# Will this change to a Trainium2 kernel pass its check?

The kernel runs 3 model parts in a row (mamba780, stable3, mt5d) on the 8 cores of one Trainium2 chip. It is written with Tile and Bass and kept as a source tree under src/, which a build step joins into one file. The check builds it, runs it in the instruction-level simulator with the race detector on, and compares the outputs with a reference. The source before the change passes.

## The change

~~~diff
--- a/src/mt5d/forward.py
+++ b/src/mt5d/forward.py
@@ -2,6 +2,7 @@
 from src.common.pipeline import accumulate, evacuate
 from src.mt5d import config as c
 Act, Alu = mybir.ActivationFunctionType, mybir.AluOpType
+GELU = Act.Gelu_apprx_tanh
 def hidden(g, p, at):
     nc, pe, act, dve = g.nc, g.pe, g.act, g.dve
     nc.tensor.wait_ge(dve.sem, at.xt)
@@ -21,7 +22,7 @@
         scaled = dve.up(nc.vector.tensor_tensor(out[:], ps, p.rb[:].unsqueeze(1).to_broadcast([128, c.HT, c.T]), Alu.mult))
         if out is p.gate:
             nc.scalar.wait_ge(dve.sem, scaled)
-            gelu = act.up(nc.scalar.activation(p.act[:], p.gate[:], Act.Gelu_apprx_tanh))
+            gelu = act.up(nc.scalar.activation(p.act[:], p.gate[:], GELU))
     nc.vector.wait_ge(act.sem, gelu)
     nc.vector.wait_ge(dve.sem, scaled)
     at.hid = dve.up(nc.vector.tensor_tensor(p.hid[:], p.act[:], p.up[:], Alu.mult))
--- a/src/schedule.py
+++ b/src/schedule.py
@@ -132,7 +132,6 @@
         t_norm.norm(g, t, at, t.x, 0)
         nc.sync.wait_ge(g.pe.sem, g.pe.n)
         t_load.out_weights(g, ins, "w_o", t.wo)
-        s_load.rest_weights(g, s, ins, at.pid)
         own_attention.projections(g, t, at)
         own_attention.scores(g, t, at)
         src.values()
@@ -144,6 +143,7 @@
     with g.section("cross attention"):
         halves = add_out.add_out(g, t, at, t.every1, t.wo, t.x, t.x1)
         nc.sync.wait_ge(g.pe.sem, at.added)
+        s_load.rest_weights(g, s, ins, at.pid)
         t_load.out_weights(g, ins, "w_co", t.wco)
         for name, tile in (("w_gate", t.wg), ("w_up", t.wu), ("w_down", t.wd)):
             t_load.rows(g, ins, name, tile)
@@ -165,7 +165,7 @@
     with g.section("forward"):
         g.stream.vectors("t_own", nc.sync, [(t.x2_own, t.x2_own[:], t.x2[:, bass.ds(at.pid * 96, 96)])], t.x2)
         t_norm.norm(g, t, at, t.x2, 2)
-        switch(g, EXP_TANH)
+        nc.scalar.preload_act_table(forward.GELU)
         forward.hidden(g, t, at)
         t_norm.spread(g, t, at)
         forward.activate(g, t, at)
~~~

## Review

The change moves s_load.rest_weights and replaces switch(g, EXP_TANH) by a preload. What does src/schedule.py show in lines 1 to 80, in the order of the sections?

~~~text
$ cat -n src/schedule.py | sed -n '1,80p'
1	from types import SimpleNamespace
2	from concourse import mybir
3	import concourse.bass as bass
4	from src.common import consts
5	from src.common.clock import warm
6	from src.common.tables import EXP_TANH, LOG_EXP, switch
7	from src.mamba780 import conv, decay, finish, gate, links, mix
8	from src.mamba780 import load as m_load
9	from src.mamba780 import norm as m_norm
10	from src.mt5d import add_out, cross_attention, forward, own_attention, prepare, source
11	from src.mt5d import load as t_load
12	from src.mt5d import norm as t_norm
13	from src.stable3 import config as sc
14	from src.stable3 import keys, masks, out, project, queries, scores, softmax, values
15	from src.stable3 import load as s_load
16	from src.stable3 import norm as s_norm
17	Engine = mybir.EngineType
18	ORDERED = {Engine.PE, Engine.Activation, Engine.DVE, Engine.Pool}
19	INT32 = mybir.dt.int32
20	def by_core(columns):
21	    return columns.rearrange("t (r c) -> t r c", r=8)
22	def mamba(g, m, s, t, at, x, ins, outs, turns):
23	    nc = g.nc
24	    with g.section("mamba in"):
25	        at.x = g.stream.vectors("m_x", nc.scalar, [(m.x, m.x[:], ins["mamba780_x"][:, :])])
26	        at.early = g.stream.vectors("m_early", nc.scalar, m_load.early(m, ins))
27	        at.rows = g.stream.vectors("rows", nc.scalar, g.vectors.loads)
28	        at.pid = nc.sync.partition_id()
29	        at.late = g.stream.vectors("m_late", nc.sync, m_load.late(m, ins, at.pid))
30	        at.w_pair = g.stream.vectors("m_pair", nc.sync, m_load.pair(m, ins))
31	        m_load.gate(g, m, ins, at)
32	        m_load.weights(g, m, ins, at, at.pid)
33	        s_load.cache(g, s.k, ins["stable3_k_past"], range(1))
34	        s_vectors = g.stream.vectors("s_vectors", nc.sync, s_load.vectors(s, ins))
35	        s_load.cache(g, s.k, ins["stable3_k_past"], range(1, 12))
36	        s_load.projections(g, s, ins)
37	        switch(g, LOG_EXP)
38	        at.ready = consts.build(g)
39	        at.cleared = links.clear(g, m)
40	        queries.clear(g, s)
41	        masks.masks(g, s, at)
42	        s_norm.constants(g, s, s_vectors)
43	        conv.diagonals(g, m, at, range(3, 5), at.early, 7)
44	        m_norm.norm(g, m, at)
45	        decay.steps(g, m, at)
46	        warm(g, 5, 4)
47	        switch(g, EXP_TANH)
48	        conv.diagonals(g, m, at, range(0, 3), at.late, 6)
49	        at.pair = conv.conv(g, m, at, m.w_pair, at.w_pair, (3, 2), (4, 5))
50	        decay.fade(g, m, at)
51	        at.vectors = g.vectors.turn(g, at.rows, 7)
52	        gate.gate(g, m, at)
53	        links.links(g, m, at)
54	        conv.skips(g, m, at)
55	        at.val = conv.conv(g, m, at, m.w_val, at.w_val, (0, 3), (6, 7))
56	        warm(g, 5, 5)
57	        links.weighted(g, m, at)
58	        warm(g, 5, 3)
59	        mix.mix(g, m, at)
60	        warm(g, 5, 3)
61	        mix.parts(g, m, at)
62	        switch(g, LOG_EXP)
63	    x.deal(m.every[:].bitcast(INT32), m.mine[:].bitcast(INT32), "R p S c -> S p R c")
64	    with g.section("turn a"):
65	        turns.turn("ADADADADADADADAD")
66	    with g.section("mamba out"):
67	        finish.finish(g, m, at)
68	    x.gather(m.y0[:], m.y[:], "R p c -> S p R c")
69	    nc.gpsimd.dma_start(out=by_core(outs[0][:, :]), in_=m.y0[:])
70	    with g.section("turn b"):
71	        turns.turn("ADADADADADADAD")
72	def stable(g, m, s, t, at, x, ins, outs, turns):
73	    nc = g.nc
74	    with g.section("attention"):
75	        own = s_load.residual(g, s, m.y0, nc.gpsimd.partition_id())
76	        s_norm.stats(g, s, at, m.y0)
77	        warm(g, 2, 14, m.y0)
78	        s_norm.norm(g, s, at, m.y0)
79	        warm(g, 2, 6)
80	        project.project(g, s, at)
~~~

Lines 1 to 80 showed the mamba part, with s_load.cache and s_load.projections on early streams and switch called at lines 37, 47 and 62. Where do s_load.rest_weights and the consumers stand in lines 80 to 159 of src/schedule.py?

~~~text
$ cat -n src/schedule.py | sed -n '80,159p'
80	        project.project(g, s, at)
81	        v_loads = s_load.cache(g, s.v, ins["stable3_v_past"], range(8))
82	        nc.sync.wait_ge(*own)
83	        nc.sync.wait_ge(g.pe.sem, at.h_read)
84	        v_loads += s_load.cache(g, s.v, ins["stable3_v_past"], range(8, 12))
85	        s_load.head_weights(g, s, ins, at.pid)
86	        for names, tiles in ((("w_q", "w_k", "w_v"), (t.wq, t.wk, t.wv)), (("w_ck", "w_cv", "w_cq"), (t.wck, t.wcv, t.wcq))):
87	            t_load.heads(g, ins, at.pid, names, tiles)
88	        values.clear(g, s, at)
89	        project.turn(g, s, at)
90	        project.product(g, s, at)
91	        queries.queries(g, s, at)
92	        scores.scores(g, s, at, 0)
93	        scored = [at.scored]
94	        project.spread(g, s, at)
95	        softmax.new_scores(g, s, at)
96	        scores.rows(g, s, at, 0, scored[0])
97	        scores.scores(g, s, at, 1)
98	        scored.append(at.scored)
99	        scores.scores(g, s, at, 2)
100	        softmax.powers(g, s, at, 0)
101	        scores.rows(g, s, at, 1, scored[1])
102	        softmax.weights(g, s, at, 0)
103	        softmax.powers(g, s, at, 1)
104	        scores.rows(g, s, at, 2, at.scored)
105	        softmax.weights(g, s, at, 1)
106	        softmax.powers(g, s, at, 2)
107	        softmax.weights(g, s, at, 2)
108	        nc.sync.wait_ge(g.pe.sem, at.scored)
109	        t_load.rows(g, ins, "mem", t.mem)
110	        values.values(g, s, at, v_loads, 0)
111	        values.values(g, s, at, v_loads, 1)
112	        values.new_weights(g, s, at)
113	        values.values(g, s, at, v_loads, 2)
114	        values.finish(g, s, at)
115	    x.gather(s.every[:, :32 * sc.B].rearrange("p (r h b) -> p r h b", r=8, h=sc.HEADS), s.mix[:], "R p h b -> S p R h b")
116	    src = source.Source(g, t)
117	    with g.section("source"):
118	        prepare.prepare(g, t)
119	        src.turn("ADADAD")
120	    with g.section("head out"):
121	        span = slice(0, sc.HEAD_OUT)
122	        out.add(g, s.y_head, s.x_head, 2, span, out.multiply(g, s, s.wo_head, 2, span))
123	    x.gather(t.x[:], s.y_head[:], "R p c -> S p R c")
124	    with g.section("source keys"):
125	        src.keys(0)
126	        src.keys(1)
127	    return src
128	def decoder(g, s, t, at, x, ins, outs, src):
129	    nc = g.nc
130	    every1, every2 = (e[:].rearrange("p (r t) -> p r t", r=8) for e in (t.every1, t.every2))
131	    with g.section("own attention"):
132	        t_norm.norm(g, t, at, t.x, 0)
133	        nc.sync.wait_ge(g.pe.sem, g.pe.n)
134	        t_load.out_weights(g, ins, "w_o", t.wo)
135	        s_load.rest_weights(g, s, ins, at.pid)
136	        own_attention.projections(g, t, at)
137	        own_attention.scores(g, t, at)
138	        src.values()
139	        own_attention.mix(g, t, at)
140	    x.gather(every1, t.mix[:], "R p t -> S p R t")
141	    with g.section("clock a"):
142	        warm(g, 7, 13)
143	    mid, tail = slice(0, sc.MID_OUT), slice(sc.MID_OUT, sc.REST_OUT)
144	    with g.section("cross attention"):
145	        halves = add_out.add_out(g, t, at, t.every1, t.wo, t.x, t.x1)
146	        nc.sync.wait_ge(g.pe.sem, at.added)
147	        t_load.out_weights(g, ins, "w_co", t.wco)
148	        for name, tile in (("w_gate", t.wg), ("w_up", t.wu), ("w_down", t.wd)):
149	            t_load.rows(g, ins, name, tile)
150	        t_norm.norm(g, t, at, t.x1, 1, halves)
151	        q = t_norm.project(g, t, at, t.wcq, 3)
152	        t_norm.spread(g, t, at)
153	        t_norm.queries(g, t, at, q, 3)
154	        cross_attention.scores(g, t, at)
155	        done = out.multiply(g, s, s.wo_rest, 2, mid)
156	        cross_attention.softmax(g, t, at)
157	        cross_attention.mix(g, t, at)
158	        out.add(g, s.y_rest, s.x_rest, 2, mid, done)
159	    x.gather(every2, t.cmix[:], "R p t -> S p R t")
~~~

Lines 1 to 80 did not show the definition of rest_weights or switch. Where are rest_weights, switch, EXP_TANH, preload_act_table and Gelu named in all of src?

~~~text
$ grep -rnE 'rest_weights|switch|EXP_TANH|LOG_EXP|preload_act_table|Gelu|w_rest|wo_rest' src
src/stable3/plan.py:13:        take(first, "wo_rest", [c.HEAD, 32, c.REST_OUT], BF16)
src/stable3/load.py:26:def rest_weights(g, p, ins, pid):
src/stable3/load.py:28:    g.stream.load(p.wo_rest, p.wo_rest[:, :, :c.MID_OUT], rows[:, :, bass.ds(pid * c.MID_OUT + 768, c.MID_OUT)])
src/stable3/load.py:29:    g.stream.load(p.wo_rest, p.wo_rest[:, :, c.MID_OUT:], rows[:, :, bass.ds(pid * c.TAIL_OUT + c.INNER, c.TAIL_OUT)])
src/schedule.py:6:from src.common.tables import EXP_TANH, LOG_EXP, switch
src/schedule.py:37:        switch(g, LOG_EXP)
src/schedule.py:47:        switch(g, EXP_TANH)
src/schedule.py:62:        switch(g, LOG_EXP)
src/schedule.py:135:        s_load.rest_weights(g, s, ins, at.pid)
src/schedule.py:155:        done = out.multiply(g, s, s.wo_rest, 2, mid)
src/schedule.py:161:        done = out.multiply(g, s, s.wo_rest, 7, tail)
src/schedule.py:168:        switch(g, EXP_TANH)
src/common/tables.py:1:LOG_EXP, EXP_TANH = "natural_log_exp_and_others", "exp_and_others"
src/common/tables.py:2:def switch(g, name):
src/common/tables.py:3:    g.nc.scalar.preload_act_table_set(name)
src/mt5d/forward.py:24:            gelu = act.up(nc.scalar.activation(p.act[:], p.gate[:], Act.Gelu_apprx_tanh))
~~~

The grep showed that rest_weights is called once, at src/schedule.py line 135, and that out.multiply reads wo_rest at lines 155 and 161. In which file is the stream that g.stream.load belongs to defined?

~~~text
$ grep -rnE 'class |stream|def load|def vectors|def waits|def wait' src
src/main.py:6:from src.common.stream import Stream
src/stable3/plan.py:3:class Plan:
src/stable3/load.py:3:def vectors(p, ins):
src/stable3/load.py:15:            g.stream.load(tile, tile[:, j], rows)
src/stable3/load.py:21:        tickets.append(g.stream.load(tiles[first // c.IN_TILE], tile[:, at:at + c.IN_LOAD, :], rows))
src/stable3/load.py:25:    g.stream.load(p.wo_head, p.wo_head[:], rows[:, :, bass.ds(pid * c.HEAD_OUT, c.HEAD_OUT)])
src/stable3/load.py:28:    g.stream.load(p.wo_rest, p.wo_rest[:, :, :c.MID_OUT], rows[:, :, bass.ds(pid * c.MID_OUT + 768, c.MID_OUT)])
src/stable3/load.py:29:    g.stream.load(p.wo_rest, p.wo_rest[:, :, c.MID_OUT:], rows[:, :, bass.ds(pid * c.TAIL_OUT + c.INNER, c.TAIL_OUT)])
src/stable3/load.py:32:    return g.stream.vectors("s_own", g.nc.gpsimd, [
src/stable3/keys.py:4:class Keys:
src/mamba780/plan.py:3:class Plan:
src/mamba780/load.py:24:    at.w_z = g.stream.load(p.w_z, p.w_z[:], ins["mamba780_w_z"].rearrange("(p k) c -> p k c", k=c.KT))
src/mamba780/load.py:27:    at.w_val = g.stream.load(p.w_val, p.w_val[:], u[:, :, bass.ds(pid * c.OWN, c.OWN)])
src/mamba780/load.py:28:    at.w_o = g.stream.load(p.w_o, p.w_o[:], ins["mamba780_w_o"].rearrange("(j p) c -> p j c", p=128))
src/schedule.py:25:        at.x = g.stream.vectors("m_x", nc.scalar, [(m.x, m.x[:], ins["mamba780_x"][:, :])])
src/schedule.py:26:        at.early = g.stream.vectors("m_early", nc.scalar, m_load.early(m, ins))
src/schedule.py:27:        at.rows = g.stream.vectors("rows", nc.scalar, g.vectors.loads)
src/schedule.py:29:        at.late = g.stream.vectors("m_late", nc.sync, m_load.late(m, ins, at.pid))
src/schedule.py:30:        at.w_pair = g.stream.vectors("m_pair", nc.sync, m_load.pair(m, ins))
src/schedule.py:34:        s_vectors = g.stream.vectors("s_vectors", nc.sync, s_load.vectors(s, ins))
src/schedule.py:166:        g.stream.vectors("t_own", nc.sync, [(t.x2_own, t.x2_own[:], t.x2[:, bass.ds(at.pid * 96, 96)])], t.x2)
src/common/section.py:1:class Count:
src/common/section.py:8:class Program:
src/common/section.py:9:    def __init__(self, tc, arena, consts, vectors, stream):
src/common/section.py:10:        self.tc, self.nc, self.arena, self.consts, self.vectors, self.stream = tc, tc.nc, arena, consts, vectors, stream
src/common/section.py:19:class Section:
src/common/section.py:28:        p.stream.enter(self.done)
src/common/arena.py:5:class Region:
src/common/arena.py:21:class Arena:
src/common/stream.py:2:class Stream:
src/common/stream.py:10:    def load(self, tensor, out, source):
src/common/stream.py:23:    def vectors(self, name, engine, loads, *sources):
src/common/consts.py:4:class Consts:
src/common/vectors.py:3:class Vectors:
src/common/exchange.py:2:class Exchange:
src/mt5d/source.py:4:class Source:
src/mt5d/plan.py:3:class Plan:
src/mt5d/load.py:10:        tickets += [g.stream.load(tile, tile[:, :, :64], rows[:, :, bass.ds(a, 64)]),
src/mt5d/load.py:11:                    g.stream.load(tile, tile[:, :, 64:], rows[:, :, bass.ds(first, count)])]
src/mt5d/load.py:15:    return [g.stream.load(tile, tile[:, 0::2, :], blocks[:96]),
(46 lines in all)
~~~

What do the Stream methods in src/common/stream.py do, and which waits gate each load?

~~~text
$ cat -n src/common/stream.py | sed -n '1,60p'
1	DEPTH = 8
2	class Stream:
3	    def __init__(self, tc):
4	        self.tc, self.nc = tc, tc.nc
5	        self.ring = [tc.alloc_semaphore(f"load{i}") for i in range(DEPTH)]
6	        self.counts, self.issued, self.done = [0] * DEPTH, 0, None
7	        self.flight = DEPTH
8	    def enter(self, done):
9	        self.counts, self.done = [0] * DEPTH, done
10	    def load(self, tensor, out, source):
11	        slot = self.issued % DEPTH
12	        sem = self.ring[slot]
13	        if self.counts[slot]:
14	            self.nc.sync.wait_ge(sem, self.counts[slot])
15	        before = (self.issued - self.flight) % DEPTH
16	        if self.flight < DEPTH and self.counts[before]:
17	            self.nc.sync.wait_ge(self.ring[before], self.counts[before])
18	        self.nc.sync.dma_start(out=out, in_=source).then_inc(sem, 16)
19	        self.issued += 1
20	        self.counts[slot] += 16
21	        self.done[(sem, self.counts[slot])] = [tensor[:]]
22	        return sem, self.counts[slot]
23	    def vectors(self, name, engine, loads, *sources):
24	        sem, count = self.tc.alloc_semaphore(name), 16 * len(loads)
25	        for _, out, source in loads:
26	            engine.dma_start(out=out, in_=source).then_inc(sem, 16)
27	        self.done[(sem, count)] = [t[:] for t in {id(t): t for t in [*sources, *(t for t, _, _ in loads)]}.values()]
28	        return sem, count
~~~

The stream counts restart at each section and record done entries; a load returns a ticket, which rest_weights drops. What does src/common/section.py do with done and finished?

~~~text
$ cat -n src/common/section.py | sed -n '1,75p'
1	class Count:
2	    def __init__(self, tc, name):
3	        self.sem, self.n = tc.alloc_semaphore(name), 0
4	    def up(self, instruction):
5	        instruction.then_inc(self.sem, 1)
6	        self.n += 1
7	        return self.n
8	class Program:
9	    def __init__(self, tc, arena, consts, vectors, stream):
10	        self.tc, self.nc, self.arena, self.consts, self.vectors, self.stream = tc, tc.nc, arena, consts, vectors, stream
11	        self.pe, self.act, self.dve, self.pool = (Count(tc, n) for n in ("pe", "act", "dve", "pool"))
12	        self.open = None
13	    def section(self, name):
14	        return Section(self, name)
15	    def finished(self, *tensors):
16	        for count in (self.pe, self.act, self.dve, self.pool):
17	            if count.n:
18	                self.open.done.setdefault((count.sem, count.n), []).extend(t[:] for t in tensors)
19	class Section:
20	    def __init__(self, program, name):
21	        self.program, self.done = program, {}
22	        self.guard = program.tc.tile_critical(name=name, done=self.done)
23	    def __enter__(self):
24	        p = self.program
25	        for count in (p.pe, p.act, p.dve, p.pool):
26	            count.n = 0
27	        p.open = self
28	        p.stream.enter(self.done)
29	        self.guard.__enter__()
30	        return self
31	    def __exit__(self, *error):
32	        self.program.open = None
33	        return self.guard.__exit__(*error)
~~~

Lines 155 and 161 of src/schedule.py call out.multiply on wo_rest, the first now in the section that issues the load. Does multiply wait on any load semaphore?

~~~text
$ cat -n src/stable3/out.py | sed -n '1,40p'
1	from concourse import mybir
2	from src.common.pipeline import accumulate
3	from src.stable3 import config as c
4	Alu = mybir.AluOpType
5	def multiply(g, p, weights, bank, cols):
6	    ps = g.arena.bank(bank)[:, :cols.stop - cols.start]
7	    done = accumulate(g, ps, ((p.every[:, c.B * i:c.B * i + 128], weights[:, i, cols]) for i in range(32)))
8	    g.finished(p.every, weights, g.arena.pairs[bank // 2])
9	    return done
10	def add(g, y, x, bank, cols, done):
11	    g.nc.vector.wait_ge(g.pe.sem, done)
12	    g.dve.up(g.nc.vector.tensor_tensor(y[:, cols], g.arena.bank(bank)[:c.B, :cols.stop - cols.start], x[:, cols], Alu.add))
13	    g.finished(y, x, g.arena.pairs[bank // 2])
~~~

The stream module showed two waits, both on the sync queue: line 14 for reuse of a ring slot, and line 17 for an earlier load if flight is below DEPTH (line 7 sets it to DEPTH). Which loads does src/mt5d/load.py put on the stream in out_weights and rows, and do they wait?

~~~text
$ cat -n src/mt5d/load.py | sed -n '1,40p'
1	import concourse.bass as bass
2	from src.mt5d import config as c
3	def heads(g, ins, pid, names, tiles):
4	    pair, side = pid // 2, pid % 2
5	    a, b = pair * 192 + side * 128, pair * 192 + 64
6	    tickets = []
7	    for name, tile in zip(names, tiles):
8	        rows = ins["mt5d_" + name].rearrange("(k p) c -> p k c", p=128)
9	        first, count = (b + side * 32, 32) if name.endswith("v") else (b, 64)
10	        tickets += [g.stream.load(tile, tile[:, :, :64], rows[:, :, bass.ds(a, 64)]),
11	                    g.stream.load(tile, tile[:, :, 64:], rows[:, :, bass.ds(first, count)])]
12	    return tickets
13	def out_weights(g, ins, name, tile):
14	    blocks = ins["mt5d_" + name].rearrange("(g x) c -> x g c", x=192)
15	    return [g.stream.load(tile, tile[:, 0::2, :], blocks[:96]),
16	            g.stream.load(tile, tile[:64, 1::2, :], blocks[128:]),
17	            g.stream.load(tile, tile[64:, 1::2, :], blocks[96:128])]
18	def rows(g, ins, name, tile):
19	    return [g.stream.load(tile, tile[:], ins["mt5d_" + name].rearrange("(k p) c -> p k c", p=128))]
~~~

Sections are entered through tc.tile_critical with a done map, in src/common/section.py line 22. Which pages and lines in docs explain tile_critical and its done map?

~~~text
$ grep -rnE 'tile_critical|done=|critical section' docs
(library or docs, not printed)
~~~

src/schedule.py line 154 calls cross_attention.scores right before out.multiply on wo_rest. Which semaphores does the tensor engine wait for there?

~~~text
$ cat -n src/mt5d/cross_attention.py | sed -n '1,55p'
1	from concourse import mybir
2	from src.common import softmax as softmax_steps
3	from src.common.arena import BF16
4	from src.common.pipeline import evacuate
5	from src.mt5d import config as c
6	Alu, Axis = mybir.AluOpType, mybir.AxisListType
7	CUTS = (slice(0, 512), slice(512, 640))
8	def scores(g, p, at):
9	    nc, pe, dve = g.nc, g.pe, g.dve
10	    nc.tensor.wait_ge(dve.sem, at.qt)
11	    at.scored = []
12	    for i in range(2):
13	        for j, cols in enumerate(CUTS):
14	            last = nc.tensor.matmul(g.arena.bank(4 + 2 * i + j)[:c.T, :cols.stop - cols.start], p.qt[:, i, :], p.ckt[:, cols], start=True, stop=True)
15	        at.scored.append(pe.up(last))
16	    g.finished(p.qt, p.ckt, *g.arena.pairs[2:])
17	def softmax(g, p, at):
18	    nc, pe, act, dve = g.nc, g.pe, g.act, g.dve
19	    at.cp = []
20	    for i in range(2):
21	        one = slice(i, i + 1)
22	        nc.vector.wait_ge(pe.sem, at.scored[i])
23	        for j, cols in enumerate(CUTS):
24	            tops = dve.up(nc.vector.tensor_reduce(p.tops[:, 2 * i + j:2 * i + j + 1], g.arena.bank(4 + 2 * i + j)[:c.T, :cols.stop - cols.start], Axis.X, Alu.max))
25	        nc.vector.wait_ge(dve.sem, tops)
26	        bias = dve.up(nc.vector.tensor_scalar(p.bias[:, one], p.tops[:, 2 * i:2 * i + 1], p.tops[:, 2 * i + 1:2 * i + 2], -c.SCALE, Alu.max, Alu.mult))
27	        nc.scalar.wait_ge(dve.sem, bias)
28	        pieces = [(p.ce[:, i, cols], g.arena.bank(4 + 2 * i + j)[:c.T, :cols.stop - cols.start], p.totals[:, 2 * i + j:2 * i + j + 1])
29	                  for j, cols in enumerate(CUTS)]
30	        at.cp.append(softmax_steps.powers(g, pieces, p.bias[:, one], c.SCALE))
31	    for i in range(2):
32	        one = slice(i, i + 1)
33	        nc.vector.wait_ge(act.sem, at.cp[i])
34	        softmax_steps.inverse(g, p.inverse[:, one], p.total[:, one], (p.totals[:, 2 * i:2 * i + 1], p.totals[:, 2 * i + 1:2 * i + 2]))
35	        at.cp[i] = dve.up(nc.vector.tensor_scalar(p.cp[:, i, :], p.ce[:, i, :], p.inverse[:, one], None, Alu.mult))
36	    g.finished(p.tops, p.bias, p.ce, p.cp, p.total, p.totals, p.inverse, *g.arena.pairs[2:])
37	def mix(g, p, at):
38	    nc, k, pe, act, dve = g.nc, g.consts, g.pe, g.act, g.dve
39	    copied = []
40	    for i in range(2):
41	        pt = g.arena.bank(i, BF16)[:, :c.MT * c.T]
42	        nc.tensor.wait_ge(dve.sem, at.cp[i])
43	        for m in range(c.MT):
44	            last = nc.tensor.transpose(pt[:, c.T * m:c.T * m + c.T], p.cp[:, i, 128 * m:128 * m + 128], k.ident[:c.T, :c.T])
45	        turned = pe.up(last)
46	        copied.append(evacuate(g, "AD"[i], p.cpt[:, i, :], pt, turned))
47	    out = g.arena.bank(3)[:c.OWN, :c.T]
48	    for i in range(2):
49	        nc.tensor.wait_ge(*copied[i])
50	        for m in range(c.MT):
51	            last = nc.tensor.matmul(out, p.cv[:, m, i, :], p.cpt[:, i, c.T * m:c.T * m + c.T], start=(i, m) == (0, 0), stop=(i, m) == (1, c.MT - 1))
52	    mixed = pe.up(last)
53	    nc.vector.wait_ge(pe.sem, mixed)
54	    dve.up(nc.vector.tensor_copy(p.cmix[:], out))
55	    g.finished(p.cp, p.cpt, p.cv, p.cmix, k.ident, *g.arena.pairs[:2])
~~~

No wait on a load ticket was seen ahead of the multiply in cross_attention.py. The docs grep pointed to docs/trainium-docs/programming-models/02-tile.md line 118 on: does Tile add any wait within a section?

~~~text
$ cat -n docs/trainium-docs/programming-models/02-tile.md | sed -n '116,170p'
(library or docs, not printed)
~~~

The docs page says that Tile adds no waits between instructions of one section, so PE relies on the kernel's waits. Which waits do src/common's helpers, accumulate among them, hold?

~~~text
$ grep -rnE 'wait_ge|^def |^    def ' src/common
src/common/clock.py:3:def warm(g, bank, count, behind=None):
src/common/section.py:2:    def __init__(self, tc, name):
src/common/section.py:4:    def up(self, instruction):
src/common/section.py:9:    def __init__(self, tc, arena, consts, vectors, stream):
src/common/section.py:13:    def section(self, name):
src/common/section.py:15:    def finished(self, *tensors):
src/common/section.py:20:    def __init__(self, program, name):
src/common/section.py:23:    def __enter__(self):
src/common/section.py:31:    def __exit__(self, *error):
src/common/arena.py:6:    def __init__(self, arena, start, end):
src/common/arena.py:8:    def again(self, skip=0):
src/common/arena.py:10:    def take(self, name, shape, dtype, owner=None):
src/common/arena.py:22:    def __init__(self, nc, stack):
src/common/arena.py:29:    def bank(self, i, dtype=F32):
src/common/stream.py:3:    def __init__(self, tc):
src/common/stream.py:8:    def enter(self, done):
src/common/stream.py:10:    def load(self, tensor, out, source):
src/common/stream.py:14:            self.nc.sync.wait_ge(sem, self.counts[slot])
src/common/stream.py:17:            self.nc.sync.wait_ge(self.ring[before], self.counts[before])
src/common/stream.py:23:    def vectors(self, name, engine, loads, *sources):
src/common/tables.py:2:def switch(g, name):
src/common/consts.py:5:    def __init__(self, region):
src/common/consts.py:17:def build(program):
src/common/consts.py:26:            nc.gpsimd.wait_ge(pool.sem, filled)
src/common/vectors.py:4:    def __init__(self, region):
src/common/vectors.py:8:    def add(self, source):
src/common/vectors.py:14:    def turn(self, g, ticket, bank):
src/common/vectors.py:17:        nc.tensor.wait_ge(*ticket)
src/common/vectors.py:19:        nc.vector.wait_ge(pe.sem, done)
src/common/exchange.py:3:    def __init__(self, collective):
src/common/exchange.py:5:    def gather(self, every, mine, pattern):
src/common/exchange.py:9:    def deal(self, every, mine, pattern):
src/common/softmax.py:3:def powers(g, pieces, shift, scale):
src/common/softmax.py:7:def inverse(g, out, total, terms=None):
src/common/softmax.py:11:        nc.vector.wait_ge(dve.sem, added)
src/common/softmax.py:13:    nc.vector.wait_ge(dve.sem, inverted)
src/common/pipeline.py:1:def accumulate(g, out, terms, start=True, stop=True):
src/common/pipeline.py:6:def evacuate(g, letter, out, ps, done):
src/common/pipeline.py:8:    engine.wait_ge(g.pe.sem, done)
src/common/norms.py:3:def factor(g, out, log, total, scale, eps):
(45 lines in all)
~~~

The src/common grep listed accumulate at src/common/pipeline.py line 1 with no wait before evacuate's at line 8. Whether PE's read falls before or after the loads land was not timed and stays open. Does the check on the changed kernel report the unordered accesses to wo_rest?

## Verdict

1. The change moves rest_weights from own attention into cross attention, and swaps switch for a Gelu preload.
2. Before: schedule.py line 135 issued both wo_rest loads in one section and line 155 read wo_rest on PE in a later one. stream.py line 21 lists wo_rest under the load values in done, so Tile added the wait between sections.
3. Now load and read share one section. The Tile page says that Tile adds no waits between the instructions of one body. rest_weights drops both tickets (load.py lines 28 and 29). out.multiply (out.py lines 5 to 9) has no wait on a ticket of wo_rest, and the grep of pipeline.py shows none in accumulate.
4. PE's wait right before multiply: scores waits on at.qt, a dve count, and on no ticket of wo_rest. The sync queue's wait on at.added orders only the loads.
5. Deadlock: the section issues 2 + 3 + 3 = 8 loads, DEPTH is 8 and counts restart, so stream.py line 14 adds no wait for a slot in this section. That path is closed.
6. Heaviest risk: PE's read of wo_rest columns mid is unordered with the first load. Timing, hence stale values, stays open; the race detector likely reports it first.

Forecast: data race.

## The check

~~~text
tile_stack_mamba780_stable3_mt5d.py: 46 modules, 1524 lines
E   concourse.bass_interp.WorkerRaceCondition: Worker process crashed during simulation: 1 (exit code 1), 2 (exit code 1), 3 (exit code 1), 4 (exit code 1), 5 (exit code 1), 6 (exit code 1), 7 (exit code 1), 8 (exit code 1)
E   Worker 1 raised bass_rust.RaceCondition: Single-core race (core 0)
E   READ(timed_kernel/s_wo_rest_173) without proper synchronization with prior op WRITE(timed_kernel/s_wo_rest_173) that updates load3 to 128, but this READ only waited on load3 >= 112. The prior op is SDMA packets on HWDGE queue of SP (qSPDynamicHW) engines 0,1,2,3,4,5,6,7,8,9,10,11,12,13,14,15 (#70 on engine 0).
E   Prior Instruction I-2594 :  SP DMACopy wait:S[load3]>=112 out=[dt.bfloat16@timed_kernel/s_wo_rest_173_set:[[7168, 80], [224, 32], [1, 96]], R64[SP_bcreg0_lo:SP_bcreg0_hi]] in=[dt.bfloat16@stable3_w_o_set:R[SP_tmp_3597][[2560, 80], [204800, 32], [1, 96]], R64[SP_bcreg0_lo:SP_bcreg0_hi]] queue=qSPDynamicHW mode=Copy oob_is_err=True cce_op=AluOpType.bypass single_packet=False ant_dge_precooked=True  update:S[load3]+=16 layer=timed_kernel
E   Current Instruction I-2643 :  PE Matmult out=[dt.float32@pair1_set:[[1024, 128], [1, 96]]] in=[dt.bfloat16@timed_kernel/s_wo_rest_173_set:[[7168, 80], [1, 96]], dt.bfloat16@timed_kernel/s_every_175_set:[[3104, 80], [1, 128]]] start_tensor_calc=True stop_tensor_calc=False tile_size=(128, 128) tile_position=(0, 0)  layer=timed_kernel
E   Prior WRITE AP: PhysicalAccessPattern(ap=[[7168, 80], [224, 32], [1, 96]], offset=0, dtype=dt.bfloat16, dynamic_ap_info=None, memref='timed_kernel/s_wo_rest_173', memsetref='timed_kernel/s_wo_rest_173_set', shape_register=None, bass_ap=None)
E   Current READ AP: PhysicalAccessPattern(ap=[[7168, 80], [1, 96]], offset=0, dtype=dt.bfloat16, dynamic_ap_info=None, memref='timed_kernel/s_wo_rest_173', memsetref='timed_kernel/s_wo_rest_173_set', shape_register=None, bass_ap=None)
E   Shadow view of prior WRITE:2708
E   Shadow view of current READ:2715
E   Prior Instruction Traceback:
E     File "test_sim_stack_mamba780_stable3_mt5d.py", line 1161, in test_tile_stack_mamba780_stable3_mt5d
E       _rtest()
E     File "test_sim_stack_mamba780_stable3_mt5d.py", line 867, in test_tile_stack_mamba780_stable3_mt5d
E       _ret = tile_stack_mamba780_stable3_mt5d_kernel(tc, ins, outs)
E     File "src/main.py:33, in tile_stack_mamba780_stable3_mt5d_kernel
E       schedule__run(g, m, s, t, common_exchange__Exchange(cc), ins, outs)
E     File "src/schedule.py:188, in schedule__run
E       schedule__decoder(g, s, t, at, x, ins, outs, src)
E     File "src/schedule.py:146, in schedule__decoder
E       stable3_load__rest_weights(g, s, ins, at.pid)
E     File "src/stable3/load.py:28, in stable3_load__rest_weights
E       g.stream.load(p.wo_rest, p.wo_rest[:, :, :stable3_config__MID_OUT], rows[:, :, stable3_load__bass.ds(pid * stable3_config__MID_OUT + 768, stable3_config__MID_OUT)])
E     File "src/common/stream.py:18, in load
E       self.nc.sync.dma_start(out=out, in_=source).then_inc(sem, 16)
E   Current Instruction Traceback:
E     File "test_sim_stack_mamba780_stable3_mt5d.py", line 1161, in test_tile_stack_mamba780_stable3_mt5d
E       _rtest()
E     File "test_sim_stack_mamba780_stable3_mt5d.py", line 867, in test_tile_stack_mamba780_stable3_mt5d
E       _ret = tile_stack_mamba780_stable3_mt5d_kernel(tc, ins, outs)
E     File "src/main.py:33, in tile_stack_mamba780_stable3_mt5d_kernel
E       schedule__run(g, m, s, t, common_exchange__Exchange(cc), ins, outs)
E     File "src/schedule.py:188, in schedule__run
E       schedule__decoder(g, s, t, at, x, ins, outs, src)
E     File "src/schedule.py:155, in schedule__decoder
E       done = stable3_out__multiply(g, s, s.wo_rest, 2, mid)
E     File "src/stable3/out.py:7, in stable3_out__multiply
E       done = common_pipeline__accumulate(g, ps, ((p.every[:, stable3_config__B * i:stable3_config__B * i + 128], weights[:, i, cols]) for i in range(32)))
E     File "src/common/pipeline.py:4, in common_pipeline__accumulate
E       last = g.nc.tensor.matmul(out, left, right, start=start and i == 0, stop=stop and i == len(terms) - 1)
E   caused by RuntimeError: in instruction I-2643: OpDebugInfo(OpDebugInfoData { op_name: None, tensorizer_id: None, filename: Some("tile_stack_mamba780_stable3_mt5d.py"), lineno: Some(291), bass_funcname: Some("common_pipeline__accumulate"), kernel_name: Some("test_tile_stack_mamba780_stable3_mt5d:timed_kernel"), 
E   (The other workers' errors are in this exception's `raised`, and on stderr.)
1 failed
~~~

## Finding the cause

The run answered that the race detector raised RaceCondition on s_wo_rest: PE's multiply waited on load3 only to 112, while the load brings it to 128. Does a ticket from rest_weights, waited for on PE ahead of the multiply, let the check pass?

The message names the PE matmul of src/schedule.py line 155 (through out.py line 7) reading s_wo_rest against the SP load of load.py line 28 that brings load3 to 128; the read waited only for 112. The change put rest_weights at line 146, inside the section that also holds the multiply. The done entry of stream.py line 21 lets Tile order a later section, not instructions of the same body, and rest_weights returned nothing to wait on. The moved line set it off. The tail load of load.py line 29 has its first reader in cross out, a later section, so the done map still covers it; the first load alone needs a wait in the body.

~~~diff
--- a/src/schedule.py
+++ b/src/schedule.py
@@ -143,7 +143,7 @@
     with g.section("cross attention"):
         halves = add_out.add_out(g, t, at, t.every1, t.wo, t.x, t.x1)
         nc.sync.wait_ge(g.pe.sem, at.added)
-        s_load.rest_weights(g, s, ins, at.pid)
+        rest = s_load.rest_weights(g, s, ins, at.pid)
         t_load.out_weights(g, ins, "w_co", t.wco)
         for name, tile in (("w_gate", t.wg), ("w_up", t.wu), ("w_down", t.wd)):
             t_load.rows(g, ins, name, tile)
@@ -152,6 +152,7 @@
         t_norm.spread(g, t, at)
         t_norm.queries(g, t, at, q, 3)
         cross_attention.scores(g, t, at)
+        nc.tensor.wait_ge(*rest)
         done = out.multiply(g, s, s.wo_rest, 2, mid)
         cross_attention.softmax(g, t, at)
         cross_attention.mix(g, t, at)
--- a/src/stable3/load.py
+++ b/src/stable3/load.py
@@ -25,8 +25,9 @@
     g.stream.load(p.wo_head, p.wo_head[:], rows[:, :, bass.ds(pid * c.HEAD_OUT, c.HEAD_OUT)])
 def rest_weights(g, p, ins, pid):
     rows = ins["stable3_w_o"].rearrange("(k p) c -> p k c", p=c.HEAD)
-    g.stream.load(p.wo_rest, p.wo_rest[:, :, :c.MID_OUT], rows[:, :, bass.ds(pid * c.MID_OUT + 768, c.MID_OUT)])
+    ticket = g.stream.load(p.wo_rest, p.wo_rest[:, :, :c.MID_OUT], rows[:, :, bass.ds(pid * c.MID_OUT + 768, c.MID_OUT)])
     g.stream.load(p.wo_rest, p.wo_rest[:, :, c.MID_OUT:], rows[:, :, bass.ds(pid * c.TAIL_OUT + c.INNER, c.TAIL_OUT)])
+    return ticket
 def residual(g, p, y0, pid):
     flat = y0[32:].rearrange("p r c -> p (r c)")
     return g.stream.vectors("s_own", g.nc.gpsimd, [
~~~

The check likely passes: PE waits for the first load of wo_rest at 16 above the section's entry count, its ring slot holds one load in this section, and the tail load is covered by the done map before cross out.

~~~text
tile_stack_mamba780_stable3_mt5d.py: 46 modules, 1526 lines
Relative error of output 0 in the simulator: 3.768e-03
Relative error of output 1 in the simulator: 4.823e-03
Relative error of output 2 in the simulator: 7.770e-03
1 passed
~~~

The fix was run again with one part left out at a time (lines of the changed kernel):
- src/schedule.py:146: needed; without it: E   NameError: name 'rest' is not defined
- src/schedule.py:155: needed; without it: E   concourse.bass_interp.WorkerRaceCondition: Worker process crashed during simulation: 1 (exit code 1), 2 (exit code 1), 3 (exit code 1), 4 (exit code 1), 5 (exit code 1), 6 (exit code 1), 7 (exit c
- src/stable3/load.py:28: needed; without it: E   NameError: name 'ticket' is not defined
- src/stable3/load.py:30: needed; without it: E   TypeError: BassTensorEngine.wait_ge() argument after * must be an iterable, not NoneType

## Why

The change moved rest_weights in src/schedule.py into the cross attention section, where out.multiply also reads wo_rest on PE. The first load (src/stable3/load.py line 28, SP queue) brings load3 to 128, but the first matmul of that multiply had waited only for load3 >= 112, so the race detector raised RaceCondition. The multiply had no wait for that load, and rest_weights returned no ticket. With the ticket returned and nc.tensor.wait_ge(*rest) placed before the multiply, the check passed; with that wait alone left out, WorkerRaceCondition came back. The Gelu preload stayed in the version that passed.

Here the check passed with the load of the mid columns in an earlier section than their multiply, or in the same section with a PE wait on its ticket, and failed in the same section without that wait.

Read before the verdict: src/schedule.py:1-80, src/schedule.py:80-159, src/common/stream.py:1-60, src/common/section.py:1-75, src/stable3/out.py:1-40, src/mt5d/load.py:1-40, src/mt5d/cross_attention.py:1-55, docs/trainium-docs/programming-models/02-tile.md:116-170.
